# Will this change to a Trainium2 kernel pass its check?

The kernel runs 3 model parts in a row (bertl, mixerl, mpt1b) on the 8 cores of one Trainium2 chip. It is written with Tile and Bass and kept as a source tree under src/, which a build step joins into one file. The check builds it, runs it in the instruction-level simulator with the race detector on, and compares the outputs with a reference. The source before the change passes.

## The change

~~~diff
--- a/src/schedule.py
+++ b/src/schedule.py
@@ -64,6 +64,12 @@
         residual.keep(k, "A")
         warm(k, 12, 0)
         link.landed(first)
+        px = k.tc.alloc_semaphore("probe")
+        with k.tc.tile_critical(name="probe", done={(px, 1): []}):
+            for sem in (link.cc.sems[0].sem, link.cc.sems[1].sem):
+                for c in range(2, 17, 2):
+                    k.nc.sync.wait_ge(sem, c)
+            k.nc.sync.nop().then_inc(px, 1)
         link.gather(a["allxA1"][:], a["x1TA"][:, 1], "R p k t -> S p R k t", hold=True)
         for m in range(3):
             up(k, "wu", "allxA0", "hidA0", m, "bertl")
~~~

## Review

The change adds a critical section named probe between link.landed(first) and link.gather in src/schedule.py, with waits on two semaphores of link.cc on the sync engine. What surrounds that place in src/schedule.py, and what is called before and after it?

~~~text
$ cat -n src/schedule.py | sed -n '1,80p'
1	from itertools import islice
2	from src.bertl import config as bertl
3	from src.bertl import loads as bertl_loads
4	from src.bertl import outproj, residual, secondnorm
5	from src.bertl import plan as bertl_plan
6	from src.bertl.attention import group_a, group_b
7	from src.common import consts, mlp, plan, rows, stream
8	from src.common.arena import Arena, plan_of
9	from src.common.ctx import BF, Ctx
10	from src.common.exchange import Link
11	from src.common.output import copy_out, rows_out, send_piece, store_pieces
12	from src.common.section import Sems
13	from src.common.warm import warm
14	from src.mixerl import channelnorm, finish, tokenmix, tokennorm
15	from src.mixerl import config as mixerl
16	from src.mixerl import loads as mixerl_loads
17	from src.mixerl import plan as mixerl_plan
18	from src.mpt1b import config as mpt1b
19	from src.mpt1b import finish as mpt1b_finish
20	from src.mpt1b import fold, norm
21	from src.mpt1b import loads as mpt1b_loads
22	from src.mpt1b import plan as mpt1b_plan
23	def run(tc, ins, outs):
24	    k = Ctx(tc, ins, outs)
25	    k.a = Arena(tc.nc, plan_of([plan.PLAN, bertl_plan.PLAN, mixerl_plan.PLAN, mpt1b_plan.PLAN]))
26	    k.sems, k.stream = Sems(tc), stream.Stream(k)
27	    k.every = [tc.nc.dram_tensor(f"every{i}", list(o.shape), BF) for i, o in enumerate(outs)]
28	    with tc.manual_schedule():
29	        tc.nc.scalar.preload_act_table_set("natural_log_exp_and_others")
30	        bertl_loads.head(k)
31	        rows.table(k)
32	        consts.matrices(k)
33	        bertl_loads.value_bias(k)
34	        consts.other_heads(k)
35	        bertl_loads.own_rows(k)
36	        bertl_loads.rest(k)
37	        bertl_loads.vectors(k, "vecs1", mixerl.VECS)
38	        mixerl_loads.weights(k)
39	        k.pid = tc.nc.sync.partition_id()
40	        first_link(k)
41	        second_link(k)
42	        third_link(k)
43	        fourth_link(k)
44	def up(k, w, x, hid, m, layer):
45	    k.stream.drip()
46	    cols, col = ("cols0", bertl.COL["b_up"]) if layer == "bertl" else ("cols1", mixerl.COL["b_c0up"])
47	    mlp.up(k, k.a[w], k.a[x], k.a[hid], m, k.a[cols], col)
48	def down(k, w, hid, j, part):
49	    k.stream.drip()
50	    mlp.down(k, k.a[w], k.a[hid], j, k.a[part])
51	def send_part(k, link, dst, src):
52	    link.scatter(k.a[dst][:], k.a[src][:], "R (S q) n -> S (R q) n", S=8)
53	def first_link(k):
54	    a = k.a
55	    with Link(k, "attention", 4, [a[n][:] for n in ("recvA", "recvB", "allxA0", "allxA1")]) as link:
56	        group_a(k)
57	        link.scatter(a["recvA"][:], a["mixA"][:], "R p S t -> S p R t")
58	        warm(k, 8, 3)
59	        outproj.project_a(k)
60	        group_b(k, lambda k: outproj.flip(k, "A"))
61	        first = link.gather(a["allxA0"][:], a["x1TA"][:, 0], "R p k t -> S p R k t", hold=None)
62	        link.scatter(a["recvB"][:], a["mixB"][:], "R p S t -> S p R t")
63	        k.nc.scalar.preload_act_table_set("gelu_apprx_tanh_and_others")
64	        residual.keep(k, "A")
65	        warm(k, 12, 0)
66	        link.landed(first)
67	        link.gather(a["allxA1"][:], a["x1TA"][:, 1], "R p k t -> S p R k t", hold=True)
68	        for m in range(3):
69	            up(k, "wu", "allxA0", "hidA0", m, "bertl")
70	        outproj.project_b(k)
71	        up(k, "wu", "allxA0", "hidA0", 3, "bertl")
72	def second_link(k):
73	    a = k.a
74	    outs = [a[n][:] for n in ("allxB", *(f"rp{j}" for j in range(6)), "ht", "ot")]
75	    with Link(k, "tokens", 10, [*outs, k.every[0][0:768, :]]) as link:
76	        mpt1b_loads.up(k)
77	        for j in range(6):
78	            for m in range(2 * j, 2 * j + 2) if j < 2 else ():
79	                up(k, "wu", "allxA1", "hidA1", m, "bertl")
80	            if j == 1:
~~~

src/schedule.py shows the probe would follow link.landed(first) at line 66 and precede the second gather at line 67, inside Link "attention" opened with 4 at line 55; two scatters and one gather come before. How does src/common/exchange.py define link.cc, scatter, gather, landed and the hold parameter?

~~~text
$ cat -n src/common/exchange.py | sed -n '1,80p'
1	from src.common import layout
2	class Link:
3	    def __init__(self, k, name, sends, outs):
4	        self.k, self.name, self.n = k, name, 0
5	        self.guard = k.tc.collective(replica_groups=layout.GROUPS, shared_outs=outs, sems=sends)
6	    def __enter__(self):
7	        self.cc = self.guard.__enter__()
8	        self.k.link = self
9	        return self
10	    def __exit__(self, *exc):
11	        assert exc[0] or self.n == len(self.cc.sems), (self.name, self.n)
12	        return self.guard.__exit__(*exc)
13	    def take(self):
14	        self.n += 1
15	        return self.cc.sems[self.n - 1]
16	    def _send(self, out, in_, hold, **word):
17	        sem = self.take()
18	        inc = self.cc.remote_dma_broadcast_einops(out, in_, remote_sem=sem, **word)
19	        if hold is not None:
20	            self.cc.wait_inc(sem, inc, acquire=[out], block_collective=hold)
21	        return sem, inc, out
22	    def landed(self, send):
23	        sem, inc, out = send
24	        self.cc.wait_inc(sem, inc, acquire=[out], block_collective=True)
25	    def scatter(self, out, in_, pattern, hold=False, **sizes):
26	        return self._send(out, in_, hold, rearrange=pattern, sizes=sizes or None)
27	    def gather(self, out, in_, pattern, hold=False, **sizes):
28	        return self._send(out, in_, hold, repeat=pattern, sizes=sizes or None)
~~~

Link.take at lines 13 to 15 of src/common/exchange.py hands sems out in order, so sems[0] belongs to the recvA scatter and sems[1] to the allxA0 gather. Hazards: the count of each sem may miss 16, remote increments may race the probe waits, and the sync engine may block. Where are the collective's methods and tile_critical in lib?

~~~text
$ grep -rnE 'def remote_dma_broadcast_einops|def wait_inc|def collective|def tile_critical|block_collective|def alloc_semaphore|def wait_ge|def nop\b' lib/concourse
(library or docs, not printed)
~~~

The grep pointed to the collective object's methods in lib/concourse/tile.py; tile_critical is declared in lib/concourse/tile_rust.pyi at line 849. What done means and what a critical section does on the engines still has to be found. Where do docs describe tile_critical?

~~~text
$ grep -rnE tile_critical docs/trainium-docs/programming-models/02-tile.md
(library or docs, not printed)
~~~

The docs page 02-tile.md has a part on critical sections that starts at line 116. What does that page say about done?

~~~text
$ cat -n docs/trainium-docs/programming-models/02-tile.md | sed -n '114,180p'
(library or docs, not printed)
~~~

Line 157 of 02-tile.md says that Tile offsets a body's waits on listed semaphores, so the waits on the two unlisted slots likely stay absolute; item 6 demands semaphores from alloc_semaphore. The size of the increments that each broadcast makes on its remote semaphore is still open; remote_dma_broadcast_einops stands at line 952 of lib/concourse/tile.py. What does it return as inc?

~~~text
$ cat -n lib/concourse/tile.py | sed -n '952,1030p'
(library or docs, not printed)
~~~

The inc of a broadcast comes from remote_sem_inc of the trigger instruction in lib/concourse/tile.py line 1009, so 16 is unconfirmed. What do the docs say on waits below the full count?

~~~text
$ grep -rnE 'wait.{0,60}(partial|below|less than|smaller|lower (value|count))|(two|several|different|concurrent|unordered).{0,40}(increment|DMAs).{0,60}semaphore|semaphore.{0,80}(two|several|different|unordered).{0,30}(increment|DMAs|engines)' docs
(library or docs, not printed)
~~~

The docs grep pointed to lines around 152 of 05-dma-engines.md, which treat the completion count of a DMA that runs on up to 16 engines: a value short of 16 leaves open which bytes have arrived. Where do library files set remote_sem_inc or remark on the increment per peer?

~~~text
$ grep -rnE 'remote_sem_inc|increments? .{0,40}(per|each|every) (peer|core|sender|engine)' lib/concourse
(library or docs, not printed)
~~~

The lib grep pointed to remote_sem_inc in mybir.pyi at lines 1175 and 1192. What does mybir.pyi say of the size of that increment?

~~~text
$ cat -n lib/concourse/mybir.pyi | sed -n '1140,1195p'
(library or docs, not printed)
~~~

The stub mybir.pyi names a class constant for increments per peer without its value, so a total of 16 stays likely. Lines near 152 of 05-dma-engines.md were named by an earlier grep and speak of partial values on a shared semaphore. What do lines 140 to 165 there say about waits below the total?

~~~text
$ cat -n docs/trainium-docs/engines/05-dma-engines.md | sed -n '138,165p'
(library or docs, not printed)
~~~

For the completion count of such a DMA, 05-dma-engines.md says that a value short of 16 leaves open which bytes have arrived; it does not speak there of the slots of a collective. Which library lines tie the race detector to semaphore waits?

~~~text
$ grep -rnE 'race (detector|detection).{0,120}(semaphore|wait|increment|sem)|(semaphore|wait|increment).{0,120}race (detector|detection)' lib/concourse
(library or docs, not printed)
~~~

The last grep pointed to lines 430 to 445 of lib/concourse/kernels/custom_comms/integration.py, where the detector rejects a later signal on semaphores in some case. What condition between waits and later increments does that docstring state?

~~~text
$ cat -n lib/concourse/kernels/custom_comms/integration.py | sed -n '415,455p'
(library or docs, not printed)
~~~

The docstring of rdh_group_entry in integration.py speaks of the semaphores that its barrier signals: if what follows lets a core leave the section before its whole group is through the hook, the detector refuses their next signal. It does not speak of the probe's slots. The detector's rule for partial counts was not seen, nor the increment per peer. Does the check reject the partial waits as a semaphore race?

## Verdict

1. The change adds waits on sync for 2, 4 and on to 16 on sems[0] and sems[1] of Link "attention", then a nop that raises px. By src/common/exchange.py lines 13 to 18 and src/schedule.py lines 57 and 61 these slots count the recvA scatter and the allxA0 gather.
2. Before, landed made one wait for the full inc (exchange.py lines 22 to 24). That wait stays, so acquire of allxA0 is unchanged, and the probe touches no tile: a data race is not opened by it.
3. Build: px is listed and gains its 1; the slots are unlisted; by 02-tile.md line 157 Tile offsets a body's waits on listed semaphores, so theirs likely stay absolute.
4. Deadlock: sync holds later loads until the arrivals. Both sends are traced before the probe, so a cycle is unlikely if order is kept; the source of manual_schedule was not read. A total below 16 would hang; inc comes from remote_sem_inc of the trigger and its value was not read, likely 16. This stays open.
5. Later increments: slots may be taken again by later Links. Whether they are, and what would then order the probe's waits with those increments, was not read. This stays open.
6. Weighs most: a wait below the total can be met by any peer's increment, since eight cores likely send to one slot without mutual order. Only the full count is unambiguous. The detector's rule lies in Rust and was not read; it likely reports the first partial wait as a semaphore race.

Forecast: semaphore race.

## The check

~~~text
tile_stack_bertl_mixerl_mpt1b.py: 41 modules, 1377 lines
E   concourse.bass_interp.WorkerRaceCondition: Worker process crashed during simulation: 1 (exit code 1), 4 (exit code 1), 7 (exit code 1)
E   Worker 1 raised bass_rust.SemaphoreRace: SP (I-1233) waits for semaphore $129 collective_0_88 >= 2, which can be met by core 0 (I-1049) (incremented it to 2) and also by core 3 (I-1049) (incremented it to 4): on hardware the wait may pass after either.
E   (The other workers' errors are in this exception's `raised`, and on stderr.)
1 failed
~~~

## Finding the cause

The verdict held: SP's wait for collective_0_88 >= 2 can be met by core 0's increment to 2 and by core 3's to 4, so each core's send adds 2. Do the crashed workers 4 and 7 name the same semaphore and value, or another one?

~~~text
$ grep -rnE 'SemaphoreRace|can be met by|collective_0_' check.log
29:bass_rust.SemaphoreRace: SP (I-1233) waits for semaphore $129 collective_0_88 >= 2, which can be met by core 0 (I-1049) (incremented it to 2) and also by core 3 (I-1049) (incremented it to 4): on hardware the wait may pass after either.
43:bass_rust.SemaphoreRace: SP (I-1233) waits for semaphore $129 collective_0_88 >= 2, which can be met by core 0 (I-1049) (incremented it to 2) and also by core 3 (I-1049) (incremented it to 4): on hardware the wait may pass after either.
57:bass_rust.SemaphoreRace: SP (I-1233) waits for semaphore $129 collective_0_88 >= 2, which can be met by core 0 (I-1049) (incremented it to 2) and also by core 6 (I-1049) (incremented it to 6): on hardware the wait may pass after either.
72:E   Worker 1 raised bass_rust.SemaphoreRace: SP (I-1233) waits for semaphore $129 collective_0_88 >= 2, which can be met by core 0 (I-1049) (incremented it to 2) and also by core 3 (I-1049) (incremented it to 4): on hardware the wait may pass after either.
~~~

All four lines name the same semaphore and value, collective_0_88 >= 2. Lines 29, 43 and 72 give the same report; line 57 names core 6's count of 6 in place of core 3's count of 4. The counts 2, 4 and 6 fit increments of 2. Which cores form the replica group in src, whose number times 2 gives the total that the final wait must reach?

~~~text
$ grep -rnE 'GROUPS|CORES|N_CORES' src
src/bertl/secondnorm.py:1:from src.bertl.config import EPS, GROUPS, ROWS, SUMS
src/bertl/secondnorm.py:7:    tiles, rows = GROUPS[g]
src/bertl/secondnorm.py:18:    rows = GROUPS[g][1]
src/bertl/config.py:3:GROUPS = {"A": (range(6), 96), "B": (range(6, 10), 64)}
src/bertl/outproj.py:1:from src.bertl.config import COL, EPS, GROUPS, ROWS
src/bertl/outproj.py:9:    rows, pair, marks = GROUPS[g][1], ROWS[g][3], []
src/bertl/outproj.py:20:    rows = GROUPS[g][1]
src/bertl/outproj.py:38:    rows, pair = GROUPS[g][1], ROWS[g][3]
src/bertl/loads.py:1:from src.bertl.config import GROUPS, VECS
src/bertl/loads.py:24:    rows.own(k, k.ins["bertl_x"], *((k.a["xo" + g], tiles[0], len(tiles)) for g, (tiles, _) in GROUPS.items()))
src/bertl/residual.py:1:from src.bertl.config import GROUPS, ROWS
src/bertl/residual.py:13:    rows = GROUPS[g][1]
src/common/home.py:3:from src.common.layout import CORES
src/common/home.py:8:        rank = arm.logical % CORES
src/common/home.py:13:            total = sum(bin(get_cc_xor_peer_info(arm.logical, r).peer_dma_mask).count("1") for r in range(1, CORES))
src/common/home.py:14:            link.cc.wait_inc(sem, total, acquire=[dst(r) for r in range(1, CORES)])
src/common/rows.py:3:from src.common.layout import CORES, Q
src/common/rows.py:9:        m = s.pool.mark(nc.gpsimd.iota(of[:], pattern=[[Q, CORES]], base=0, channel_multiplier=1))
src/common/rows.py:13:        m = s.dve.mark(nc.vector.scalar_tensor_tensor(out=of[:], in0=tile[:].broadcast_to([128, CORES]), scalar=float(128 - Q), in1=of[:], op0=ALU.mult, op1=ALU.add))
src/common/layout.py:1:CORES = 8
src/common/layout.py:4:GROUPS = [list(range(CORES))]
src/common/exchange.py:5:        self.guard = k.tc.collective(replica_groups=layout.GROUPS, shared_outs=outs, sems=sends)
~~~

src/common/layout.py lines 1 and 4 give one group of 8 cores, and the message shows 2 per core's increment, so the full count is 8 times 2, which is 16, the last value of the probe's range. Does a single wait for 16 on each slot cure the race?

The message names SP's wait for collective_0_88 >= 2, which core 0's I-1049 meets at count 2 and core 3's I-1049 at count 4. The added loop for c in range(2, 17, 2) in src/schedule.py issues this wait on sync. The slot comes from cc.sems through src/common/exchange.py lines 13 to 18, where one send per core increments it. src/common/layout.py lines 1 and 4 put 8 cores in one group; at 2 per core the total is 16. The sends of different cores have no order among each other, so each count below 16 can likely be reached by different cores' arrivals, and the wait may pass after either. At 16 every core's increment is needed, so the count is unambiguous.

~~~diff
--- a/src/schedule.py
+++ b/src/schedule.py
@@ -67,8 +67,7 @@
         px = k.tc.alloc_semaphore("probe")
         with k.tc.tile_critical(name="probe", done={(px, 1): []}):
             for sem in (link.cc.sems[0].sem, link.cc.sems[1].sem):
-                for c in range(2, 17, 2):
-                    k.nc.sync.wait_ge(sem, c)
+                k.nc.sync.wait_ge(sem, 16)
             k.nc.sync.nop().then_inc(px, 1)
         link.gather(a["allxA1"][:], a["x1TA"][:, 1], "R p k t -> S p R k t", hold=True)
         for m in range(3):
~~~

The check likely passes: sync waits once per slot for 16, which needs all eight cores' increments, so no two cores' arrivals can meet it alone. The remaining doubt is a later send on the same slot that is not ordered behind sync's wait.

~~~text
tile_stack_bertl_mixerl_mpt1b.py: 41 modules, 1376 lines
Relative error of output 0 in the simulator: 3.098e-03
Relative error of output 1 in the simulator: 4.708e-03
Relative error of output 2 in the simulator: 5.436e-03
1 passed
~~~

## Why

In src/schedule.py the probe made sync wait on two slots of link.cc for 2, 4 and so on to 16. The SemaphoreRace reports on collective_0_88 name SP's wait for 2, which core 0's increment to 2 could meet and also core 3's to 4 or, in another report, core 6's to 6. With one wait for 16 left on each slot, the check passed. That patch removed the lower waits on both slots together, so the runs do not isolate the waits for 4 to 14 or the second slot.

In these runs the probe with waits for part of what several cores' sends add to a slot failed, while waits for the whole count held: link.landed with its send's inc and, in the version that passed, the probe's waits for 16 too.

Read before the verdict: src/schedule.py:1-80, src/common/exchange.py:1-80, docs/trainium-docs/programming-models/02-tile.md:114-180, lib/concourse/tile.py:952-1030, lib/concourse/mybir.pyi:1140-1195, docs/trainium-docs/engines/05-dma-engines.md:138-165, lib/concourse/kernels/custom_comms/integration.py:415-455.
